# Will this change to a Trainium2 kernel pass its check?

The kernel runs 4 model parts in a row (aimv2, gmlpb, mamba370, rnnt) on the 8 cores of one Trainium2 chip. It is written with Tile and Bass and kept as a source tree under src/, which a build step joins into one file. The check builds it, runs it in the instruction-level simulator with the race detector on, and compares the outputs with a reference. The source before the change passes.

## The change

~~~diff
--- a/src/aimv2/dense.py
+++ b/src/aimv2/dense.py
@@ -9,7 +9,7 @@
 from src.gmlpb.loads import constants
 from src.mamba370 import weights
 EARLY = 4
-ISSUE = {1: "down01", 2: "win1", 4: "win2", 5: "down10"}
+ISSUE = {1: "win2", 2: "wout1"}
 def dense(k):
     nc = k.nc
     with section(k, "aimv2_dense"):
@@ -20,14 +20,14 @@
                 offset.row_sum(k, sums, 4 * h + c)
             k.stream.release(f"wp{h}", *sums.at[f"WS{4 * h + 3}"])
         diagonal = offset.diagonal(k, sums)
-        k.stream.issue("wzv")
+        k.stream.issue("down00")
         rows = constants(k, k.io[0])
         own.last_sums()
         own.sums(0)
         own.last_root()
         c = own.sums(1)
         k.pe.hold(nc.sync, c)
-        k.stream.issue("wpg")
+        k.stream.issue("down02")
         ready = [own.last_turn(k.bank[6])]
         own.root()
         for lane, c in ready:
@@ -35,15 +35,12 @@
         gate_up.ahead(k, 0, (k.bank[0], k.bank[1]))
         ready += own.turn((k.bank[7], k.bank[6]))
         gate_up.ahead(k, 1, (k.bank[2], k.bank[3]))
-        k.stream.take(nc.vector)
         nc.scalar.preload_act_table_set(SILU)
         def behind(g):
             if g in ISSUE:
                 k.stream.issue(ISSUE[g])
             if g == 1:
-                weights.halves(k)
-            if 2 <= g <= 4:
-                weights.fold(k, g - 2)
+                weights.half_taps(k)
         ready = gate_up.gate_up(k, ready, behind)
         nc.scalar.preload_act_table_set(LN_EXP)
         k.act(nc.scalar.activation(k["hf"][:], k["spread"][:, vectors.A_LOG], ACT.Exp))
@@ -79,7 +76,7 @@
         pairs = (k.bank[6], k.bank[4]), seconds[0:2]
         sums = gate_up.later(k, 0, pairs[0])
         k.pe.hold(nc.sync, sums[1])
-        k.stream.issue("wout1")
+        k.stream.issue("down10")
         gelued = list(dense_in.gelu_first(k, counts, banks))
         k.act.hold(nc.tensor, done[1])
         gate_up.later(k, 1, pairs[1], 0, EARLY)
--- a/src/common/vectors.py
+++ b/src/common/vectors.py
@@ -17,7 +17,7 @@
     "prow": (RECV + 8704, [128, 768], BF16),
     "hf": (CONST + 4352, [128, 4], F32),
     "h0": (CONST + 1664, [SEQ, 512], BF16),
-    "ghalf": (CONST + 4640, [128, 4], F32),
+    "arrived": (CONST + 4640, [1, 4], F32),
 }
 def column(k, name, n):
     return k["cols"][:, FIRST[name]:FIRST[name] + n]
--- a/src/gmlpb/dense_out.py
+++ b/src/gmlpb/dense_out.py
@@ -1,9 +1,10 @@
 from src.aimv2 import gate_up
-from src.aimv2.down import first_part, rest_out, rest_sums
+from src.aimv2.down import first_part
 from src.common.dims import ABC, ALU, LN_EXP
-from src.common.pe import Feed, warm
+from src.common.pe import warm
 from src.common.section import behind, finished, section
-from src.gmlpb.spatial import FIRST, LOADED
+from src.gmlpb.spatial import FIRST
+from src.mamba370 import weights
 from src.mamba370.own import norm_in, turned
 from src.rnnt import drive, loop
 def dense_out(k):
@@ -12,6 +13,7 @@
         nc.scalar.preload_act_table_set(LN_EXP)
         prod, y, out = k["prod"], k["y1"], k.bank[4]
         u, row = k["uT"], slice(96, 97)
+        gains = weights.gains(k)
         k.stream.ready(nc.tensor, "wout0", "wout1")
         nc.tensor.matmul(out[0:ABC, :], k["ones"][row, 0:ABC], k["brow"][row, 0:512], start=True, stop=False)
         for g in range(3):
@@ -22,6 +24,10 @@
                 for i in range(2):
                     half = slice(64 * i, 64 * i + 64)
                     dve.hold(nc.tensor, dve(nc.vector.tensor_tensor(prod[half, tiles], k["recv3_1"][half].rearrange("p (j i) t -> p i j t", i=2)[:, i], u[half, tiles], ALU.mult)))
+            if g == 0:
+                dve.hold(nc.sync)
+                k.stream.issue("wzv")
+                k.stream.take(nc.vector)
             for t in range(4 * g, 4 * g + 4):
                 mm = nc.tensor.matmul(out[0:ABC, :], prod[:, t, :], k[f"wout{t // 6}"][:, t % 6, :], start=False, stop=t == 11)
         c = pe(mm)
@@ -38,18 +44,30 @@
         finished(k, "y1T", (k.act, copied))
         multiplied = gate_up.later_mul(k, 1, (k.bank[5], k.bank[7]))
         finished(k, "hid", (dve, multiplied))
+        k.pool.hold(nc.tensor, gains)
+        vector, scalar = (nc.vector, dve), (nc.scalar, k.act)
+        folded = weights.fold(k, "pg", (k.bank[2], k.bank[4]), (scalar, vector))
+        dve.hold(nc.tensor, sent)
+        folded.append(weights.fold_dt(k, k.bank[0], *scalar))
+        k.stream.release("wpg", pe, pe.n)
+        dve.hold(nc.tensor, multiplied)
+        folded += weights.fold(k, "val", (k.bank[5], k.bank[7]), (scalar, vector))
         dve.hold(nc.vector, multiplied)
         first_part(k, k.bank[FIRST], summed)
+        for lane, c in folded[0:2]:
+            lane.hold(nc.tensor, c)
+        folded += weights.fold(k, "z", (k.bank[2], k.bank[4]), (scalar, scalar))
+        k.stream.release("wzv", pe, pe.n)
+        finished(k, "gdiag", (pe, pe.n))
+        finished(k, "wf", *folded)
         loop.first(k, k.bank[3])
         drive.bias_columns(k)
-        dve.hold(nc.tensor, multiplied)
-        rest = Feed(rest_sums(k, k.bank[2], 0, LOADED))
-        rest.drain()
         summed = pe.n
-        last = warm(k, k.bank[4], 1)
+        last = warm(k, k.bank[6], 1)
         k.pool(nc.gpsimd.memset(k["pre"][:, :, 0:4], 0.0))
-        rest_out(k, k.bank[2], summed, "x1_1")
-        finished(k, [f"bank{b}" for b in (0, 1, 2, 3, 5, FIRST, 7)], (pe, summed), (dve, dve.n), (k.act, copied))
-        finished(k, "bank4", (pe, last))
+        for b, at in zip((2, 4, 0, 5, 7, 2, 4), folded, strict=True):
+            finished(k, f"bank{b}", (pe, summed), at)
+        finished(k, ["bank1", "bank3"], (pe, summed), (dve, dve.n), (k.act, copied))
+        finished(k, "bank6", (pe, last), (dve, dve.n))
         behind(k)
 
--- a/src/mamba370/loads.py
+++ b/src/mamba370/loads.py
@@ -10,6 +10,6 @@
     return lambda k: [(ALL, k.ins["mamba370_w_o"][1024 * h:1024 * h + 1024, 0:512].rearrange("(k p) n -> p k n", p=128))]
 def _own(k):
     return [(ALL, k.ins["mamba370_w_o"][bass.ds(k.core * 256, 256), 512:1024].rearrange("(f p) n -> p f n", p=128))]
-W_IN = [("wzv", [128, 2, 8, 256], _zv), ("wpg", [128, 8, 260], _pg), ("wf", [128, 4, 772], None)]
+W_IN = [("wpg", [128, 8, 260], _pg), ("wzv", [128, 2, 8, 256], _zv), ("wf", [128, 4, 772], None)]
 W_OUT = [*[(f"mwo{h}", [128, 8, 512], _out(h)) for h in range(2)], ("mwos", [128, 2, 512], _own)]
 
--- a/src/mamba370/plan.py
+++ b/src/mamba370/plan.py
@@ -3,6 +3,7 @@
 from src.common.dims import AB, BF16, CORES, F32
 from src.mamba370.config import DIM, T
 PLAN = {
+    "gdiag": (W + 59136, [128, 8, 128], BF16),
     "dtap": (W + 41856, [128, 16, 128], BF16),
     "dskip": (W + 45952, [128, 2, 128], BF16),
     "hn": (W + 16896, [AB, 512], BF16),
--- a/src/mamba370/sequence.py
+++ b/src/mamba370/sequence.py
@@ -109,7 +109,7 @@
             part.out(t, *(act if t % 2 else dve))
         k.pe.hold(nc.sync, opened)
         k.stream.issue("rin1")
-        left.take(6)
+        left.take(7)
         finished(k, ["bank3", "bank4", "bank6"], (k.pe, opened))
         finished(k, "bank0", (k.pe, k.pe.n))
         for t, b in enumerate((5, 1, 2, 7)):
--- a/src/mamba370/weights.py
+++ b/src/mamba370/weights.py
@@ -1,22 +1,37 @@
 from src.common.dims import ALU
 from src.common.vectors import SKIP, column
-def halves(k):
+PARTS = {"z": 0, "val": 256, "pg": 512}
+def half_taps(k):
     taps = column(k, "taps", 16)
     k.dve.hold(k.nc.vector)
     k.dve(k.nc.vector.tensor_scalar(taps, taps, 0.5, None, ALU.mult))
-    k.dve(k.nc.vector.tensor_scalar(k["ghalf"][:], column(k, "mamba370_g_a", 8)[:, 4:8], 0.5, None, ALU.mult))
-def fold(k, part):
-    nc, dve, wf, cols = k.nc, k.dve, k["wf"], column(k, "mamba370_g_a", 8)
-    name, src, n = ("wpg", k["wpg"], 260) if part == 2 else ("wzv", k["wzv"][:, part], 256)
-    k.stream.ready(nc.vector, name)
-    lo, g, half = 256 * part, k["ghalf"][:] if part == 0 else cols[:, 4:8], (0.5, ALU.mult) if part == 0 else (None,)
+def gains(k):
+    shape, g = [128, 8, 128], column(k, "mamba370_g_a", 8)
+    return k.pool(k.nc.gpsimd.tensor_tensor(k["gdiag"][:], k["ident"][:].unsqueeze(1).to_broadcast(shape), g.unsqueeze(2).to_broadcast(shape), ALU.mult))
+def _source(k, part):
+    return ("wpg", k["wpg"]) if part == "pg" else ("wzv", k["wzv"][:, part == "val"])
+def _copy(k, out, src, engine, lane, scale):
+    if engine is k.nc.scalar:
+        return lane, lane(engine.mul(out, src, scale))
+    return lane, lane(engine.tensor_scalar(out, src, scale, None, ALU.mult))
+def fold(k, part, banks, engines):
+    nc, out, lo = k.nc, [], PARTS[part]
+    name, src = _source(k, part)
+    k.stream.ready(nc.tensor, name)
+    for n, (bank, at) in enumerate(zip(banks, engines, strict=True)):
+        for i in range(2):
+            for half in (2 * n + i, 2 * n + i + 4):
+                last = nc.tensor.matmul(bank[:, 256 * i:256 * i + 256], k["gdiag"][:, half, :], src[:, half, 0:256], start=half < 4, stop=half >= 4)
+        k.pe.hold(at[0], k.pe(last))
+        out.append(_copy(k, k["wf"][:, 2 * n:2 * n + 2, lo:lo + 256], bank[:].rearrange("p (i f) -> p i f", i=2), *at, 0.5 if part == "z" else 1.0))
+    return out
+def fold_dt(k, bank, engine, lane):
+    nc = k.nc
     for kt in range(4):
-        last = nc.vector.tensor_scalar(wf[:, kt, lo:lo + n], src[:, kt, 0:n], cols[:, kt:kt + 1], half[0], ALU.mult, *half[1:])
-    dve(last)
-    dve.hold(nc.vector)
-    for kt in range(4):
-        last = nc.vector.scalar_tensor_tensor(wf[:, kt, lo:lo + n], src[:, kt + 4, 0:n], g[:, kt:kt + 1], wf[:, kt, lo:lo + n], ALU.mult, ALU.add)
-    k.stream.release(name, dve, dve(last), last=part > 0)
+        for half in (kt, kt + 4):
+            last = nc.tensor.matmul(bank[:, 4 * kt:4 * kt + 4], k["gdiag"][:, half, :], k["wpg"][:, half, 256:260], start=half < 4, stop=half >= 4)
+    k.pe.hold(engine, k.pe(last))
+    return _copy(k, k["wf"][:, :, 768:772], bank[:, 0:16].rearrange("p (t h) -> p t h", t=4), engine, lane, 1.0)
 def tap_diagonals(k):
     nc = k.nc
     for j in range(16):
--- a/src/rnnt/last.py
+++ b/src/rnnt/last.py
@@ -2,16 +2,15 @@
 from src.common.dims import LN_EXP, SIGMOID
 from src.common.pe import Feed
 from src.common.section import behind, finished, section
-from src.gmlpb.spatial import LOADED
 from src.mamba370 import own
 from src.rnnt import drive, loop, mlp
 LOADS = {0: "rup0", 2: "rup1", 3: "rdn0", 5: "rdn1"}
-FIRST = (2, 1, 0, 0, 0, 0, 0, 0, 0, 0)
-REST = (0, 0, 1, 1, 1, 0, 1, 1, 1, 1)
+FIRST = (1, 1, 0, 0, 0, 0, 0, 0, 0, 0)
+REST = (1, 1, 1, 1, 1, 1, 1, 1, 1, 2)
 def last(k):
     nc = k.nc
     with section(k, "last"):
-        rest = Feed(rest_sums(k, k.bank[5], LOADED, 22))
+        rest = Feed(rest_sums(k, k.bank[5], 0, 22))
         padded = k.pool(nc.gpsimd.memset(k["trC"][:], 0.0))
         gained = own.gained(k)
         product = Feed(own.w_out(k, gained, k.bank[2]))
--- a/src/schedule.py
+++ b/src/schedule.py
@@ -10,17 +10,17 @@
 from src.mamba370.sequence import sequence
 from src.rnnt.last import last
 from src.rnnt import loads as rnnt_loads
-LOADS = [*gmlpb_loads.POSITION, *aimv2_loads.FIRST, *mamba_loads.W_IN, *aimv2_loads.DOWN[0],
-         *gmlpb_loads.W_IN, gmlpb_loads.W_OUT[0], aimv2_loads.DOWN[1][0], gmlpb_loads.W_OUT[1], aimv2_loads.DOWN[1][1], mamba_loads.W_OUT[2], aimv2_loads.DOWN[1][2],
+LOADS = [*gmlpb_loads.POSITION, *aimv2_loads.FIRST, *aimv2_loads.DOWN[0], *gmlpb_loads.W_IN, *gmlpb_loads.W_OUT, aimv2_loads.DOWN[1][0],
+         *mamba_loads.W_IN, aimv2_loads.DOWN[1][1], mamba_loads.W_OUT[2], aimv2_loads.DOWN[1][2],
          *mamba_loads.W_OUT[:2], *rnnt_loads.GATES[2:], *rnnt_loads.GATES[:2], *rnnt_loads.DENSE]
 SLOT = [*range(14), 1,
         0, 2, 3,
-        4, 5, 6,
-        7, 0, 2, 14,
-        8, 10, 9,
-        0, 11, 13, 12,
-        2, 7, 1, 14,
-        10, 3, 13, 12, 0]
+        4, 5, 6, 14, 7,
+        8, 9, 4, 5,
+        6, 10, 11,
+        12, 13,
+        1, 7, 14, 9,
+        10, 5, 13, 12, 4]
 def run(k):
     attention(k)
     turn = "R e S t -> S e R t"
@@ -31,11 +31,11 @@
     exchange.send(k, *[(k[f"recv3_{q}"][:], k[f"send3_{q}"][:], "R f S t -> S f R t") for q in range(2)])
     dense_out(k)
     exchange.send(k, (k["recv4"][:], k["send4"][:], "R p q l -> S p R q l"))
-    arrived = k.nc.gpsimd.tensor_copy(k["ghalf"][0:1, 0:1], k["recv4"][0:1, 0, 0, 0:1])
+    arrived = k.nc.gpsimd.tensor_copy(k["arrived"][0:1, 0:1], k["recv4"][0:1, 0, 0, 0:1])
     early = outputs.gather_early(k, arrived)
     sequence(k)
     exchange.send(k, *[(k[f"recv5_{f}"][:], k[f"send5_{f}"][:], "R p S l -> S p R l") for f in range(2)])
-    arrived = k.nc.gpsimd.tensor_copy(k["ghalf"][0:1, 1:2], k["recv5_1"][0:1, 0, 0:1])
+    arrived = k.nc.gpsimd.tensor_copy(k["arrived"][0:1, 1:2], k["recv5_1"][0:1, 0, 0:1])
     with k.tc.issue_after(arrived.ins):
         exchange.send(k, *[(k[f"recvb_{i}"][:], k[f"sendb_{i}"][:], "R p S q l -> S p R q l") for i in range(2)])
     outputs.store_early(k, *early)
~~~

## Review

The diff reorders LOADS and changes SLOT in src/schedule.py and moves the Mamba weight folding from the Vector engine in dense to matmuls in dense_out. Starting from the hunk in src/gmlpb/dense_out.py: what does the whole section look like before the change, which banks does each statement use, and what waits already stand ahead of them?

~~~text
$ cat -n src/gmlpb/dense_out.py | sed -n '1,60p'
1	from src.aimv2 import gate_up
2	from src.aimv2.down import first_part, rest_out, rest_sums
3	from src.common.dims import ABC, ALU, LN_EXP
4	from src.common.pe import Feed, warm
5	from src.common.section import behind, finished, section
6	from src.gmlpb.spatial import FIRST, LOADED
7	from src.mamba370.own import norm_in, turned
8	from src.rnnt import drive, loop
9	def dense_out(k):
10	    nc, pe, dve = k.nc, k.pe, k.dve
11	    with section(k, "gmlpb_out"):
12	        nc.scalar.preload_act_table_set(LN_EXP)
13	        prod, y, out = k["prod"], k["y1"], k.bank[4]
14	        u, row = k["uT"], slice(96, 97)
15	        k.stream.ready(nc.tensor, "wout0", "wout1")
16	        nc.tensor.matmul(out[0:ABC, :], k["ones"][row, 0:ABC], k["brow"][row, 0:512], start=True, stop=False)
17	        for g in range(3):
18	            tiles = slice(4 * g, 4 * g + 4)
19	            if g < 2:
20	                dve.hold(nc.tensor, dve(nc.vector.tensor_tensor(prod[:, tiles], k["recv3_0"][:, tiles], u[:, tiles], ALU.mult)))
21	            else:
22	                for i in range(2):
23	                    half = slice(64 * i, 64 * i + 64)
24	                    dve.hold(nc.tensor, dve(nc.vector.tensor_tensor(prod[half, tiles], k["recv3_1"][half].rearrange("p (j i) t -> p i j t", i=2)[:, i], u[half, tiles], ALU.mult)))
25	            for t in range(4 * g, 4 * g + 4):
26	                mm = nc.tensor.matmul(out[0:ABC, :], prod[:, t, :], k[f"wout{t // 6}"][:, t % 6, :], start=False, stop=t == 11)
27	        c = pe(mm)
28	        for h in range(2):
29	            k.stream.release(f"wout{h}", pe, c)
30	        pe.hold(nc.vector, c)
31	        added = dve(nc.vector.tensor_tensor(y[:], out[0:ABC, :], k["y0_0"][:, 0:512], ALU.add))
32	        finished(k, "y1", (dve, added))
33	        k.first.drain()
34	        summed = pe.n
35	        sent = norm_in(k, added, k.bank[0])
36	        finished(k, "send4", (dve, sent))
37	        copied = turned(k, added, k.bank[1])
38	        finished(k, "y1T", (k.act, copied))
39	        multiplied = gate_up.later_mul(k, 1, (k.bank[5], k.bank[7]))
40	        finished(k, "hid", (dve, multiplied))
41	        dve.hold(nc.vector, multiplied)
42	        first_part(k, k.bank[FIRST], summed)
43	        loop.first(k, k.bank[3])
44	        drive.bias_columns(k)
45	        dve.hold(nc.tensor, multiplied)
46	        rest = Feed(rest_sums(k, k.bank[2], 0, LOADED))
47	        rest.drain()
48	        summed = pe.n
49	        last = warm(k, k.bank[4], 1)
50	        k.pool(nc.gpsimd.memset(k["pre"][:, :, 0:4], 0.0))
51	        rest_out(k, k.bank[2], summed, "x1_1")
52	        finished(k, [f"bank{b}" for b in (0, 1, 2, 3, 5, FIRST, 7)], (pe, summed), (dve, dve.n), (k.act, copied))
53	        finished(k, "bank4", (pe, last))
54	        behind(k)
~~~

The section uses bank4 for the output sum, bank0 for norm_in, bank1 for turned, banks 5 and 7 for later_mul and k.bank[FIRST] for first_part; k.first.drain() stands at line 33. FIRST and LOADED are imported from src/gmlpb/spatial.py. Which bank is FIRST, and what does k.first hold?

~~~text
$ cat -n src/gmlpb/spatial.py | sed -n '1,70p'
1	from src.aimv2 import gate_up
2	from src.aimv2.dense import EARLY
3	from src.aimv2.down import first_pieces
4	from src.common.dims import ALU
5	from src.common.pe import Feed
6	from src.common.section import behind, finished, section
7	from src.gmlpb.config import RUNS, parts
8	BANKS = (0, 3, 1, 2)
9	FIRST = 6
10	LOADED = 8
11	def spatial(k):
12	    nc, pe = k.nc, k.pe
13	    with section(k, "gmlpb_spatial"):
14	        recv, wposT = k["recv2"], k["wposT"]
15	        copied = []
16	        for q in range(2):
17	            for th in range(2):
18	                ps = k.bank[BANKS[2 * q + th]]
19	                for r in range(RUNS):
20	                    for rows, cols in parts(q):
21	                        mm = nc.tensor.matmul(ps[rows, 0:384], recv[:, r, cols], wposT[:, r, 384 * th:384 * th + 384], start=r == 0, stop=r == RUNS - 1)
22	                pe.hold(nc.vector, pe(mm))
23	                out, off = (t.rearrange("p (c t) -> p c t", c=4) for t in (ps[:, 0:384], k["goff"][:, q, 384 * th:384 * th + 384]))
24	                copied.append((k.dve, k.dve(nc.vector.scalar_tensor_tensor(k[f"send3_{q}"][:, 4 * th:4 * th + 4, :], out, k["ucols"][:, 12 + q:13 + q], off, ALU.mult, ALU.add))))
25	        for q in range(2):
26	            finished(k, f"send3_{q}", copied[2 * q + 1])
27	        for b, c in zip(BANKS, copied):
28	            finished(k, f"bank{b}", c)
29	        pair = (k.bank[5], k.bank[7])
30	        sums = gate_up.later(k, 1, pair, EARLY)
31	        gate_up.later_tanh(k, 1, pair[0], sums[0])
32	        k.first = Feed(first_pieces(k, 1, k.bank[FIRST], 0, LOADED))
33	        k.first.take(3)
34	        finished(k, f"bank{FIRST}", (pe, sums[1]))
35	        behind(k)
~~~

The section text shows that dense_out imports first_part, rest_out and rest_sums from src/aimv2/down.py, and the diff drops two of them and starts rest_sums at 0 in src/rnnt/last.py. Which down tiles do first_sums and rest_sums read, and in what order?

~~~text
$ cat -n src/aimv2/down.py | sed -n '1,60p'
1	from src.common.dims import ABC, ALU, D
2	from src.common.pe import Feed
3	from src.common.section import finished
4	TILES = 22
5	def first_pieces(k, n, bank, lo=0, hi=TILES, cols=slice(0, 512), late=(TILES, 0)):
6	    nc = k.nc
7	    for f in range(lo, hi):
8	        if f == late[0]:
9	            k.dve.hold(nc.tensor, late[1])
10	        k.stream.ready(nc.tensor, f"down{n}{f // 8}")
11	        last = nc.tensor.matmul(bank[0:ABC, cols], k["hid"][:, f, 0:ABC], k[f"down{n}{f // 8}"][:, f % 8, cols], start=f == lo, stop=f == hi - 1)
12	        if f == hi - 1:
13	            k.pe(last)
14	        yield
15	def first_sums(k, *args, **kwargs):
16	    Feed(first_pieces(k, *args, **kwargs)).drain()
17	    return k.pe.n
18	def first_part(k, bank, count):
19	    k.pe.hold(k.nc.vector, count)
20	    finished(k, ["x1_0", "x1p"], (k.dve, k.dve(k.nc.vector.tensor_tensor(k["x1p"][:], bank[0:ABC, :], k["x1_0"][:, 512:1024], ALU.add))))
21	def first_out(k, n, bank, cols=slice(0, 512), count=None):
22	    k.pe.hold(k.nc.vector, count)
23	    place = slice(512 * n + cols.start, 512 * n + cols.stop)
24	    x = k["x1p"][:, cols] if n else k["x1_0"][:, place]
25	    c = k.dve(k.nc.vector.tensor_tensor(k["y0_0"][:, place], bank[0:ABC, cols], x, ALU.add))
26	    finished(k, "y0_0", (k.dve, c))
27	    return c
28	def rest_sums(k, bank, lo, hi):
29	    nc = k.nc
30	    for f in range(lo, hi):
31	        for n in range(2):
32	            k.stream.ready(nc.tensor, f"down{n}{f // 8}")
33	            last = nc.tensor.matmul(bank[D * n:D * n + D, :], k["hid"][:, f, ABC:ABC + D], k[f"down{n}{f // 8}"][:, f % 8, :], start=f == lo, stop=f == hi - 1)
34	        if f == hi - 1:
35	            k.pe(last)
36	        if f % 2:
37	            yield
38	def release(k, *pieces):
39	    for j in pieces:
40	        for n in range(2):
41	            k.stream.release(f"down{n}{j}", k.pe, k.pe.n)
42	def rest_out(k, bank, count, name):
43	    k.pe.hold(k.nc.vector, count)
44	    finished(k, name, (k.dve, k.dve(k.nc.vector.tensor_tensor(k[name][:], bank[:], k["x1_1"][:], ALU.add))))
~~~

The diff changes LOADS and SLOT in src/schedule.py together with the places of issue. Where over the whole of src/ does the stream class live, and where is each issue, take, ready and release of a stream made?

~~~text
$ grep -rnE 'stream\.(issue|take|ready|release)|left\.take|class Stream|class Feed|SLOT|stream =' src
src/main.py:25:    k.stream = Stream(k, schedule.LOADS, schedule.SLOT)
src/aimv2/down.py:10:        k.stream.ready(nc.tensor, f"down{n}{f // 8}")
src/aimv2/down.py:32:            k.stream.ready(nc.tensor, f"down{n}{f // 8}")
src/aimv2/down.py:41:            k.stream.release(f"down{n}{j}", k.pe, k.pe.n)
src/aimv2/project.py:12:            k.stream.ready(nc.tensor, f"wo{h // 4}")
src/aimv2/project.py:28:                k.stream.release(f"wo{j}", k.pe, c)
src/aimv2/dense.py:21:            k.stream.release(f"wp{h}", *sums.at[f"WS{4 * h + 3}"])
src/aimv2/dense.py:23:        k.stream.issue("wzv")
src/aimv2/dense.py:30:        k.stream.issue("wpg")
src/aimv2/dense.py:38:        k.stream.take(nc.vector)
src/aimv2/dense.py:42:                k.stream.issue(ISSUE[g])
src/aimv2/dense.py:82:        k.stream.issue("wout1")
src/aimv2/attention.py:60:        k.stream.issue("wo0")
src/aimv2/attention.py:62:        k.stream.issue("up2")
src/aimv2/attention.py:104:        k.stream.issue("gate3")
src/aimv2/gate_up.py:20:            k.stream.ready(k.nc.tensor, name)
src/aimv2/gate_up.py:28:                k.stream.release(f"{m}{f // 4}", k.pe, k.pe.n)
src/aimv2/gate_up.py:30:                k.stream.release("gu5", k.pe, k.pe.n)
src/schedule.py:16:SLOT = [*range(14), 1,
src/common/arena.py:9:SLOT = 8 * KB
src/common/arena.py:10:SLOTS = 14
src/common/arena.py:11:EXTRA = RING + SLOT * SLOTS
src/common/stream.py:1:from src.common.arena import RING, SLOT, SLOTS
src/common/stream.py:4:class Stream:
src/common/stream.py:7:        self.lane = [Lane(k.tc, f"slot{s}") for s in range(SLOTS + 1)]
src/common/stream.py:24:        return self.k.place(name, RING + SLOT * s, shape)
src/common/pe.py:18:class Feed:
src/gmlpb/dense_in.py:31:        k.stream.ready(nc.tensor, name)
src/gmlpb/dense_in.py:53:            k.stream.ready(nc.tensor, *[name for name, *_ in pieces])
src/gmlpb/dense_in.py:61:        k.stream.release(f"win{j}", pe, pe.n)
src/gmlpb/plan.py:1:from src.common.arena import CONST, EXTRA, RECV, RING, SLOT
src/gmlpb/plan.py:5:WPP = [*(RING + 13 * SLOT + 1536 * i for i in range(4)), *(EXTRA + 1536 * i for i in range(4))]
src/gmlpb/dense_out.py:15:        k.stream.ready(nc.tensor, "wout0", "wout1")
src/gmlpb/dense_out.py:29:            k.stream.release(f"wout{h}", pe, c)
src/gmlpb/offset.py:6:    k.stream.ready(nc.scalar, name)
src/gmlpb/position.py:7:        k.stream.ready(g, name)
src/mamba370/partial.py:13:        k.stream.ready(g, "mwos")
src/mamba370/sequence.py:22:        k.stream.issue("rin0")
src/mamba370/sequence.py:74:        k.stream.release("wf", k.pe, k.pe.n)
src/mamba370/sequence.py:94:        left.take(3)
(57 lines in all)
~~~

FIRST is bank 6 and LOADED is 8; first_pieces and rest_sums call k.stream.ready for each down piece, and rest_sums now starts at 0 in src/rnnt/last.py. The grep named src/common/stream.py line 4 as the home of Stream. How do issue, take, ready and release work there, and what happens to a load whose predecessor is not yet released?

~~~text
$ cat -n src/common/stream.py | sed -n '1,80p'
1	from src.common.arena import RING, SLOT, SLOTS
2	from src.common.lanes import Lane
3	from src.common.section import finished
4	class Stream:
5	    def __init__(self, k, loads, slots):
6	        self.k, self.loads, self.next = k, loads, 0
7	        self.lane = [Lane(k.tc, f"slot{s}") for s in range(SLOTS + 1)]
8	        self.slot = {load[0]: s for load, s in zip(loads, slots, strict=True)}
9	        self.holder, self.freed = {}, set()
10	        self.credit, self.arrival = {}, {}
11	        k.lanes += self.lane
12	        k.loose |= set(self.lane)
13	    def restart(self):
14	        self.credit, self.arrival = {}, {}
15	    def take(self, engine):
16	        name, shape, _ = self.loads[self.next]
17	        s = self.slot[name]
18	        old = self.holder.get(s)
19	        assert old is None or old in self.freed, f"{name} would overwrite {old}, which is still in use"
20	        for lane, count in self.credit.pop(s, ()):
21	            lane.hold(engine, count)
22	        self.holder[s] = name
23	        self.next += 1
24	        return self.k.place(name, RING + SLOT * s, shape)
25	    def issue(self, upto):
26	        k = self.k
27	        while upto not in self.holder.values() or self.holder[self.slot[upto]] != upto:
28	            name, _, parts = self.loads[self.next]
29	            t, lane = self.take(k.nc.sync), self.lane[self.slot[name]]
30	            for where, src in parts(k):
31	                lane.dma(k.nc.sync.dma_start(out=t[where], in_=src))
32	            self.arrival[name] = lane.n
33	            finished(k, name, (lane, lane.n))
34	    def ready(self, engine, *names):
35	        for name in names:
36	            if name in self.arrival:
37	                self.lane[self.slot[name]].hold(engine, self.arrival[name])
38	    def release(self, name, lane, count, last=True, also=()):
39	        s = self.slot[name]
40	        arrived = [(self.lane[s], self.arrival[name])] if name in self.arrival else []
41	        finished(self.k, name, *arrived, (lane, count), *also)
42	        if last:
43	            self.credit[s] = ((lane, count), *also)
44	            self.freed.add(name)
~~~

Stream.take asserts that the old holder of the slot was released, holds the engine on its credit, and restart clears credit and arrival; wf is taken with no DMA. Which names make up the load lists that src/schedule.py places, who calls restart, and which other lines issue, take or release a load by name?

~~~text
$ grep -rnE '^(POSITION|FIRST|DOWN|W_IN|W_OUT|GATES|DENSE|UP|GU|W|REST|RING|CONST|RECV|LATE|EXTRA|WORK|SEND|KB) *=|restart\(|W \+ |left = |release\(k|stream\.(issue|release|take)\("r|take\(nc|EXTRA \+|RING \+' src
src/aimv2/down.py:38:def release(k, *pieces):
src/aimv2/norm.py:14:            s.take(nc.vector, "squares", f"SQ{i}")
src/aimv2/norm.py:18:            s.take(nc.scalar, "junk", f"SQ{i}")
src/aimv2/norm.py:28:        s.take(nc.vector, f"xn{i % XN}", f"T{i}")
src/aimv2/norm.py:33:        s.take(nc.tensor, i % 2, f"D{i}")
src/aimv2/plan.py:8:    "wqkv": (W + 20480, [128, 3, 8, 128], BF16),
src/aimv2/plan.py:9:    "qT": (W + 26624, [128, T], BF16),
src/aimv2/plan.py:10:    "kT": (W + 29184, [128, T], BF16),
src/aimv2/plan.py:11:    "v": (W + 31744, [128, 10, 128], BF16),
src/aimv2/plan.py:12:    "garows": (W + 34400, [128, 8], BF16),
src/aimv2/plan.py:13:    "ga": (W + 34400 + 256, [128, 8], F32),
src/aimv2/plan.py:14:    "stats1": (W + 34688, [128, 2, 16], F32),
src/aimv2/plan.py:15:    "junk": (W + 34816, [128, DIM], BF16),
src/aimv2/plan.py:16:    "squares": (W + 31744, [128, DIM], BF16),
src/aimv2/plan.py:17:    **{f"xn{i}": (W + 36864 + 2048 * i, [128, DIM], BF16) for i in range(XN)},
src/aimv2/plan.py:18:    **{f"xt{i}": (W + 45056 + 2048 * i, [128, DIM], BF16) for i in range(TILES)},
src/aimv2/plan.py:19:    **{f"p{i}": (W + 36864 + 2560 * i, [128, T], BF16) for i in range(NP)},
src/aimv2/plan.py:20:    **{f"pT{i}": (W + 45056 + 2560 * i, [128, TILES, 128], BF16) for i in range(NT)},
src/aimv2/plan.py:21:    "diag": (W + 52736, [128, 4, 128], BF16),
src/aimv2/plan.py:22:    "rb": (W + 53760, [128, 512], F32),
src/aimv2/plan.py:24:    "send1b": (EXTRA + 6144, [128, 8, D], BF16),
src/aimv2/plan.py:32:    "x1_1": (W + 4096, [128, 512], F32),
src/aimv2/plan.py:33:    "h2_0": (W + 6144, [ABC, DIM], BF16),
src/aimv2/plan.py:34:    "h2_1": (W + 8192, [128, 512], BF16),
src/aimv2/plan.py:35:    "h2T": (W + 9216, [128, 8, OWN], BF16),
src/aimv2/plan.py:36:    "y0_0": (W + 12352, [ABC, DIM], BF16),
src/aimv2/plan.py:37:    "y0_1": (W + 14400, [128, 512], BF16),
src/aimv2/plan.py:38:    "stats2": (W + 15424, [128, 16], F32),
src/aimv2/plan.py:39:    "hid": (W + 32768, [128, 22, OWN], BF16),
src/aimv2/plan.py:40:    "sg0": (W + 39808, [128, 3, OWN], BF16),
src/aimv2/plan.py:41:    "sg1": (W + 40768, [128, 3, OWN], BF16),
src/aimv2/plan.py:42:    "x1p": (W + 39808, [ABC, 512], F32),
src/aimv2/plan.py:43:    "dth": (W + 6144, [128, 5, D], BF16),
src/aimv2/plan.py:44:    "dpart": (W + 39808, [128, 5, D], F32),
src/aimv2/plan.py:45:    "xo_0": (W + 59136, [ABC, DIM], BF16),
src/aimv2/plan.py:46:    "xo_1": (W + 61184, [128, 512], BF16),
src/aimv2/dense.py:38:        k.stream.take(nc.vector)
src/aimv2/loads.py:10:FIRST = [(f"wo{j}", [128, 4, 1024], _cols("aimv2_w_o", 0, 1024, 512 * j, 512 * j + 512)) for j in range(2)]
src/aimv2/loads.py:14:DOWN = [[(f"down{n}{j}", [128, 8, 512], _down(n, j, cnt)) for j, cnt in enumerate((8, 8, 6))] for n in range(2)]
src/aimv2/attend.py:34:            s.take(nc.scalar, f"p{t % NP}", f"T{t}_1")
(140 lines in all)
~~~

The list named src/aimv2/plan.py lines 45 and 46, where xo_0 starts at W + 59136, exactly the offset of the new gdiag of 8*128*2 = 2048 bytes, and aimv2/loads.py for DOWN; restart callers were cut off. Hazards to close: gdiag's memory, slot order and releases, bank reuse in dense_out, the down sums dropped from dense_out. Who else lies at W + 56000 and above, and what are the other load lists and restart callers?

~~~text
$ grep -rnE '\(W \+ (5[3-9]|6[0-9])[0-9]{3}|\(RING|\(EXTRA|^(POSITION|W_IN|W_OUT|GATES|DENSE|W|RING|LATE|EXTRA|CONST) *=|restart\(|left =|release\("?(rin|win|mwo|rup|rdn|gu|wpos)|\.release\(name|release\(f"|down\.release|def place' src
src/aimv2/down.py:41:            k.stream.release(f"down{n}{j}", k.pe, k.pe.n)
src/aimv2/project.py:28:                k.stream.release(f"wo{j}", k.pe, c)
src/aimv2/plan.py:22:    "rb": (W + 53760, [128, 512], F32),
src/aimv2/plan.py:24:    "send1b": (EXTRA + 6144, [128, 8, D], BF16),
src/aimv2/plan.py:45:    "xo_0": (W + 59136, [ABC, DIM], BF16),
src/aimv2/plan.py:46:    "xo_1": (W + 61184, [128, 512], BF16),
src/aimv2/dense.py:21:            k.stream.release(f"wp{h}", *sums.at[f"WS{4 * h + 3}"])
src/aimv2/attend.py:85:    def place(self, b):
src/aimv2/gate_up.py:28:                k.stream.release(f"{m}{f // 4}", k.pe, k.pe.n)
src/aimv2/gate_up.py:30:                k.stream.release("gu5", k.pe, k.pe.n)
src/common/section.py:5:        lane.restart()
src/common/section.py:6:    k.stream.restart()
src/common/kit.py:26:    def place(self, name, offset, shape, dtype=BF16):
src/common/arena.py:5:CONST = 0
src/common/arena.py:8:RING = 86 * KB
src/common/arena.py:11:EXTRA = RING + SLOT * SLOTS
src/common/arena.py:18:    def place(self, name, offset, shape, dtype=BF16):
src/common/stream.py:13:    def restart(self):
src/common/lanes.py:4:    def restart(self):
src/gmlpb/dense_in.py:61:        k.stream.release(f"win{j}", pe, pe.n)
src/gmlpb/plan.py:5:WPP = [*(RING + 13 * SLOT + 1536 * i for i in range(4)), *(EXTRA + 1536 * i for i in range(4))]
src/gmlpb/plan.py:12:    "wdiag": (W + 62720, [ABC + 1, CORES, ABC], BF16),
src/gmlpb/plan.py:19:    "send3_1": (W + 54432, [128, CORES, ABC], BF16),
src/gmlpb/plan.py:20:    "prod": (W + 55968, [128, TILES, ABC], BF16),
src/gmlpb/plan.py:21:    "gvn": (W + 59040, [ABC, HALF], BF16),
src/gmlpb/plan.py:22:    "uT": (W + 62112, [128, TILES, ABC], BF16),
src/gmlpb/dense_out.py:29:            k.stream.release(f"wout{h}", pe, c)
src/gmlpb/loads.py:23:POSITION = [(f"wp{h}", [ABC, 4, T], _w_pos(h)) for h in range(2)]
src/gmlpb/loads.py:24:W_IN = [(f"win{j}", [128, 4, 1024], _w_in(j)) for j in (1, 2, 0)]
src/gmlpb/loads.py:25:W_OUT = [(f"wout{h}", [128, 6, DIM], _w_out(h)) for h in range(2)]
src/mamba370/sequence.py:93:        k.first = left = Feed(first_pieces(k, 1, bank[0], LOADED))
src/mamba370/sequence.py:126:        k.stream.release("mwos", *s.at["Y3"])
src/mamba370/plan.py:11:    "mstats": (W + 64896, [128, 8], F32),
src/mamba370/plan.py:24:    "gt": (W + 54144, [128, 1280], BF16),
src/mamba370/plan.py:25:    "fd0": (W + 56704, [128, 1280], BF16),
src/mamba370/plan.py:27:    "lt0": (W + 59264, [128, 1280], BF16),
src/mamba370/plan.py:28:    "lt1": (W + 61824, [128, 1280], BF16),
src/mamba370/plan.py:35:    "send5_0": (EXTRA + 6144, [128, CORES, AB], BF16),
src/mamba370/plan.py:36:    "send5_1": (EXTRA + 7168, [128, CORES, AB], BF16),
src/mamba370/own.py:48:                        k.stream.release(f"mwo{h}", k.pe, k.pe.n)
(62 lines in all)
~~~

The list put gvn at W + 59040 and lt0 at W + 59264 around gdiag, and left restart to src/common/section.py. The dense_out hunk moves warm from bank4 to bank6, which is FIRST and is read on Vector by first_part at src/aimv2/down.py line 20. That is a bank hazard: what does warm write, and does it make Tensor wait for Vector?

~~~text
$ cat -n src/common/pe.py | sed -n '1,50p'
1	from src.common.dims import ALU, BF16
2	def mm(k, out, lhsT, rhs, start, stop=False):
3	    return k.nc.tensor.matmul(out, lhsT, rhs, start=start, stop=stop, skip_group_check=True)
4	def flip(k, bank, src, n, tiles, width=128):
5	    step = 1024 // tiles
6	    ps = bank[:].bitcast(BF16).rearrange("p (t n) -> p t n", n=step)
7	    for t in range(tiles):
8	        last = k.nc.tensor.transpose(ps[0:width, t, 0:n], src[:, width * t:width * t + width], k["ident"][0:n, 0:n])
9	    return ps[0:width, :, 0:n], k.pe(last)
10	def flip_out(k, out, view, count, cols=None):
11	    k.pe.hold(k.nc.vector, count)
12	    if cols is None:
13	        return k.dve(k.nc.vector.tensor_copy(out, view))
14	    tiles = view.shape[1]
15	    for t in range(tiles):
16	        c = k.dve(k.nc.vector.tensor_scalar(out[:, t, :], view[:, t, :], cols[:, t:t + 1], cols[:, tiles + t:tiles + t + 1], ALU.mult, ALU.add))
17	    return c
18	class Feed:
19	    def __init__(self, *pieces):
20	        self.queue = list(pieces)
21	    def add(self, *pieces):
22	        self.queue += pieces
23	    def take(self, n=1):
24	        for i in range(n):
25	            while self.queue:
26	                try:
27	                    next(self.queue[0])
28	                    break
29	                except StopIteration:
30	                    self.queue.pop(0)
31	            else:
32	                return i
33	        return n
34	    def drain(self):
35	        while self.take():
36	            pass
37	def warm(k, bank, n, columns=512):
38	    for _ in range(n):
39	        last = k.nc.tensor.matmul(bank[:, 0:columns], k["ones"][:], k["ones"][:, 0:1].to_broadcast([128, columns]), start=True, stop=True)
40	    return k.pe(last)
~~~

warm at src/common/pe.py lines 37 to 40 writes all 512 columns of the bank with no hold. Between first_part and warm the diff leaves the holds on folded[0:2] and fold z, fold val having gone before, plus loop.first(k, bank3) and drive.bias_columns. Does either of these hold Tensor on a Vector count taken after first_part?

~~~text
$ grep -rnE 'def |hold\(|bank\[|matmul|LOADED|stream|ready|rest|^(GATES|DENSE)|\[128, |dve\(' src/rnnt
src/rnnt/drive.py:4:GATES = (("r", 0, 3), ("n", 2, 4), ("z", 1, 6))
src/rnnt/drive.py:5:def sums(k, bank):
src/rnnt/drive.py:6:    return k.bank[bank][:, 0:4 * A].rearrange("p (t a) -> p t a", t=4)
src/rnnt/drive.py:7:def biases(k, names):
src/rnnt/drive.py:10:            mm(k, sums(k, bank), k["ident"][:], k["rbias"][:, 4 * gate:4 * gate + 4].unsqueeze(2).to_broadcast([128, 4, A]), True)
src/rnnt/drive.py:11:def bias_columns(k):
src/rnnt/drive.py:12:    return k.dve(k.nc.vector.tensor_copy(k["rbias"][:], column(k, "rnnt_b_in", 12)))
src/rnnt/drive.py:13:def drive(k, ready):
src/rnnt/drive.py:15:    k.stream.ready(nc.tensor, "rin0", "rin1")
src/rnnt/drive.py:16:    k.dve.hold(nc.tensor, ready)
src/rnnt/drive.py:25:        k.stream.release(f"rin{h}", pe, pe.n)
src/rnnt/last.py:1:from src.aimv2.down import first_out, release, rest_out, rest_sums
src/rnnt/last.py:5:from src.gmlpb.spatial import LOADED
src/rnnt/last.py:11:def last(k):
src/rnnt/last.py:14:        rest = Feed(rest_sums(k, k.bank[5], LOADED, 22))
src/rnnt/last.py:17:        product = Feed(own.w_out(k, gained, k.bank[2]))
src/rnnt/last.py:19:        own.squares(k, gained, 0, k.bank[1])
src/rnnt/last.py:21:        scale = own.scale(k, own.squares(k, gained, 1, k.bank[1]), k.bank[1])
src/rnnt/last.py:26:        ready = own.add(k, scale, k.bank[2], summed, "y2T0")
src/rnnt/last.py:27:        driven = drive.drive(k, ready)
src/rnnt/last.py:28:        k.pool.hold(nc.vector, padded)
src/rnnt/last.py:30:        def between(i):
src/rnnt/last.py:32:                k.pe.hold(nc.sync)
src/rnnt/last.py:33:                k.stream.issue(LOADS[i])
src/rnnt/last.py:35:                at["rows"] = own.rows(k, at.get("second", ready), k.bank[2], f"y2T{i // 7}")
src/rnnt/last.py:37:                at["sums"] = own.add_up(k, i - 5, k.bank[1])
src/rnnt/last.py:42:            rest.take(REST[i])
src/rnnt/last.py:44:                at["rest"] = k.pe.n
src/rnnt/last.py:47:                mlp.early(k, ready)
src/rnnt/last.py:48:        def after(i):
src/rnnt/last.py:50:                own.rows_out(k, at["rows"], k.bank[2], i // 7)
src/rnnt/last.py:52:                first_out(k, 1, k.bank[0], count=at["first"])
src/rnnt/last.py:54:                at["second"] = own.add(k, scale, k.bank[1], at["sums"], "y2T1")
src/rnnt/last.py:56:                rest_out(k, k.bank[5], at["rest"], "y0_1")
src/rnnt/loop.py:6:def _sums(k, bank, i):
src/rnnt/loop.py:8:        return k.bank[N][:, 4 * A + 4 * SEQ * i:4 * A + 4 * SEQ * (i + 1)].rearrange("p (t b) -> p t b", t=4)
src/rnnt/loop.py:10:def _slot(t, i):
src/rnnt/loop.py:12:def _back(k, bank, gate, state, i):
src/rnnt/loop.py:18:def first(k, bank):
src/rnnt/loop.py:21:    k.pe.hold(nc.vector, c)
(143 lines in all)
~~~

drive.bias_columns is one Vector copy with no hold; the pattern showed loop.first beginning at src/rnnt/loop.py line 18 and a hold of Vector on a Tensor count at line 21, but the list was cut there. Does the rest of loop.first make Tensor wait for any Vector count, so that warm on bank6 would be ordered after first_part?

~~~text
$ cat -n src/rnnt/loop.py | sed -n '1,50p'
1	from src.common.dims import A, ACT, ALU, SEQ, STEPS
2	from src.common.pe import flip, mm
3	from src.rnnt import drive
4	R, N, Z = 3, 4, 6
5	BACK = ((R, 0), (N, 2), (Z, 1))
6	def _sums(k, bank, i):
7	    if bank == N:
8	        return k.bank[N][:, 4 * A + 4 * SEQ * i:4 * A + 4 * SEQ * (i + 1)].rearrange("p (t b) -> p t b", t=4)
9	    return _slot(drive.sums(k, bank), i)
10	def _slot(t, i):
11	    return t[:, :, SEQ * i:SEQ * i + SEQ]
12	def _back(k, bank, gate, state, i):
13	    out = _sums(k, bank, i)
14	    for t in range(4):
15	        for kt in range(4):
16	            last = mm(k, out[:, t], k[f"rback{kt // 2}"][:, kt % 2, gate, 128 * t:128 * t + 128], state[:, kt, :], False, kt == 3)
17	    return k.pe(last)
18	def first(k, bank):
19	    nc, dve = k.nc, k.dve
20	    view, c = flip(k, bank, k["h0"][:], SEQ, 4)
21	    k.pe.hold(nc.vector, c)
22	    dve(nc.vector.tensor_copy(k["h0T"][:], view))
23	    return dve(nc.vector.tensor_copy(k["state0"][:], view))
24	def early(k, *banks):
25	    k.stream.ready(k.nc.tensor, "rback0", "rback1")
26	    for bank, gate in BACK:
27	        if bank in banks:
28	            _back(k, bank, gate, k["h0T"], 0)
29	def loop(k, driven, between, after):
30	    nc, pe, act, dve = k.nc, k.pe, k.act, k.dve
31	    rg, zg, ng, rn, rn2, gap, part = (k[n] for n in ("rg", "zg", "ng", "rn", "rn2", "gap", "part"))
32	    done, moved = {R: driven["r"], N: driven["n"], Z: driven["z"]}, 0
33	    for i in range(STEPS):
34	        old, new = k[f"state{i % 2}"], k[f"state{1 - i % 2}"]
35	        if i:
36	            dve.hold(nc.tensor, moved)
37	            done = {bank: _back(k, bank, gate, _slot(k["trC"], i - 1), i) for bank, gate in BACK}
38	        pe.hold(nc.scalar, done[R])
39	        c = act(nc.scalar.activation(rg[:], _sums(k, R, i), ACT.Sigmoid))
40	        act.hold(nc.vector, c)
41	        pe.hold(nc.vector, done[N])
42	        dve(nc.vector.tensor_tensor(rn[:], rg[:], _sums(k, N, i), ALU.mult))
43	        dve.hold(nc.vector)
44	        c = dve(nc.vector.tensor_tensor(rn2[:], rn[:], _slot(drive.sums(k, N), i), ALU.add))
45	        dve.hold(nc.scalar, c)
46	        c = act(nc.scalar.activation(ng[:], rn2[:], ACT.Tanh))
47	        pe.hold(nc.scalar, done[Z])
48	        read = act(nc.scalar.activation(zg[:], _sums(k, Z, i), ACT.Sigmoid))
49	        act.hold(nc.vector, c)
50	        dve(nc.vector.tensor_tensor(gap[:], old[:], ng[:], ALU.subtract))
~~~

loop.first flips h0 on Tensor and holds Vector on that count; lines 18 to 23 hold Tensor on nothing. Whether bank6 stays unordered now rests on what hold does and whether anything else orders accesses inside a section. From the imports of src/common/stream.py: how does Lane in src/common/lanes.py turn a hold into a wait, and what does it do with the largest count?

~~~text
$ cat -n src/common/lanes.py | sed -n '1,60p'
1	class Lane:
2	    def __init__(self, tc, name):
3	        self.sem, self.n, self.seen = tc.alloc_semaphore(name), 0, {}
4	    def restart(self):
5	        self.n, self.seen = 0, {}
6	    def __call__(self, inst, by=1):
7	        inst.then_inc(self.sem, by)
8	        self.n += by
9	        return self.n
10	    def dma(self, inst):
11	        return self(inst, 16)
12	    def hold(self, engine, count=None):
13	        count = self.n if count is None else count
14	        if count > self.seen.get(engine.engine, 0):
15	            engine.wait_ge(self.sem, count)
16	            self.seen[engine.engine] = count
17	class Ring:
18	    def __init__(self, items):
19	        self.items, self.turn = list(items), -1
20	        self.credit = [None] * len(self.items)
21	    def take(self, *engines):
22	        self.turn += 1
23	        credit = self.credit[self.turn % len(self.items)]
24	        for lane, count in credit or ():
25	            for engine in engines:
26	                lane.hold(engine, count)
27	        return self.items[self.turn % len(self.items)]
28	    def give(self, *credit):
29	        self.credit[self.turn % len(self.items)] = credit
30	class Steps:
31	    def __init__(self, k):
32	        self.k, self.at, self.reader = k, {}, {}
33	    def need(self, engine, *names):
34	        for name in names:
35	            lane, count = self.at[name]
36	            lane.hold(engine, count)
37	    def mark(self, name, lane, inst):
38	        self.at[name] = (lane, lane(inst))
39	    def take(self, engine, buffer, reader):
40	        if buffer in self.reader:
41	            self.need(engine, self.reader[buffer])
42	        self.reader[buffer] = reader
~~~

The earlier list named src/common/section.py lines 5 and 6 as the place where lanes and stream are restarted. The remaining doubt on bank6 is whether a section adds waits by itself between Tensor and Vector accesses to one bank. What do section, finished and behind do there?

~~~text
$ cat -n src/common/section.py | sed -n '1,60p'
1	from contextlib import contextmanager
2	@contextmanager
3	def section(k, name):
4	    for lane in k.lanes:
5	        lane.restart()
6	    k.stream.restart()
7	    k.used, k.early, done = {}, {}, {}
8	    with k.tc.tile_critical(name=name, done=done):
9	        yield
10	        ends = [(lane, lane.n) for lane in k.lanes if lane.n and lane not in k.loose]
11	        for tensor_name, tensor in k.used.items():
12	            for lane, count in k.early.get(tensor_name, ends):
13	                done.setdefault((lane.sem, count), []).append(tensor[:])
14	        for lane in k.lanes:
15	            if lane.n:
16	                done.setdefault((lane.sem, lane.n), [])
17	    k.used = None
18	def finished(k, names, *at):
19	    last = {}
20	    for lane, count in at:
21	        last[lane] = max(count, last.get(lane, 0))
22	    at = tuple(last.items())
23	    for n in [names] if isinstance(names, str) else names:
24	        k.early[n] = at
25	def behind(k):
26	    t = k["scrap"]
27	    k.dve(k.nc.vector.memset(t[0:1, 0:1], 0.0))
28	    k.act(k.nc.scalar.copy(t[32:33, 0:1], k["eps"][32:33, :]))
29	    if k.pool.n:
30	        k.pool.hold(k.nc.gpsimd)
31	        k.pool(k.nc.gpsimd.memset(t[64:65, 0:1], 0.0))
~~~

Lane.hold waits only for the count it is given, and section adds no wait of its own in the lines read; it records ends for the tile_critical block. Bank6 therefore has no wait between first_part and warm. Still open are the slot table, the load lists, wf, gdiag at W + 59136 and the readers of the down pieces. What does the check report?

## Verdict

1. The change folds the Mamba weights on Tensor in dense_out and moves warm from bank4 to bank6.
2. Bank6 is FIRST (src/gmlpb/spatial.py line 9). first_part reads it on Vector (src/aimv2/down.py line 20), after Tensor's sums and after later_mul's count.
3. Before, warm wrote bank4. Its Vector reader is line 31 of src/gmlpb/dense_out.py, so bank6 was not overwritten in this section after first_part.
4. Now warm writes all 512 columns of bank6 (src/common/pe.py line 39) with no hold. The holds of Tensor after first_part are folded[0:2], whose Vector count was taken before first_part, and stream.ready for wzv, a load. loop.first and bias_columns hold Tensor on nothing (src/rnnt/loop.py lines 18-23, src/rnnt/drive.py lines 11-12). The fold's k.pe.hold makes the copying engine wait for Tensor, the wrong direction.
5. Lane.hold waits for exactly its count (src/common/lanes.py lines 12-16), and the only hold in src/common/section.py is that of Pool on its own lane in behind (line 30); none there is of Tensor. The finished entry for bank6 concerns later sections.
6. Banks 2 and 4 for fold z are closed: folded[0:2] holds Tensor on the Scalar and Vector copies of pg.
7. Open: the slots of SLOT, wf in slot 5, gdiag against gvn (W + 59040), lt0 and xo_0, and rest_sums from 0. None was shown to fail; the unordered write of bank6 weighs most.

Forecast: data race.

## The check

~~~text
tile_stack_aimv2_gmlpb_mamba370_rnnt.py: 51 modules, 2299 lines
E   concourse.bass_interp.WorkerRaceCondition: Worker process crashed during simulation: 1 (exit code 1), 2 (exit code 1), 3 (exit code 1), 4 (exit code 1), 5 (exit code 1), 6 (exit code 1), 7 (exit code 1), 8 (exit code 1)
E   Worker 1 raised bass_rust.PsumBankConflict: PSUM bank conflict (core 0): DVE READ(bank6) and the earlier PE WRITE(bank6) both use PSUM bank 6, partitions 0-31, and nothing orders them: the earlier instruction is PE instruction #1413 and engine DVE is only synchronized with PE instructions through #1400. Two engines may not access one 2048-byte PSUM bank within the same 32-partition quadrant at the same time, reads included and whether or not their bytes overlap (here partitions 0-127 on PE and 0-95 on DVE): the bank is one single-ported RAM per partition and the hardware does not arbitrate. On trn2 the NEFF runs to completion and NRT reports TRAINIUM_NC_ERROR_TYPE_PSUM_COLLISION (NRT_EXEC_COMPLETED_WITH_ERR, code 1004), a colliding read can return corrupted data and a colliding Activation or DVE write is mostly dropped; measured for every pairing of a PE write, an Activation read or write and a DVE read or write in one block, clean across quadrants and across banks. Order the two with a semaphore wait, or put them on different banks. (neuron-cc's scheduler fences such pairs, in a
E   Prior Instruction I-2723 :  PE Matmult out=[dt.float32@bank6_set:[[512, 128], [1, 512]]] in=[dt.bfloat16@timed_kernel/ones_99_set:[[128, 128], [0, 512]], dt.bfloat16@timed_kernel/ones_99_set:[[128, 128], [1, 128]]] start_tensor_calc=True stop_tensor_calc=True tile_size=(128, 128) tile_position=(0, 0)  update:S[pe]++1 layer=timed_kernel
E   Current Instruction I-2697 : DVE TensorTensor wait:S[dve]>=149 out=[dt.float32@timed_kernel/x1p_2696_set:[[512, 96], [1, 512]]] in=[dt.float32@bank6_set:[[512, 96], [1, 512]], dt.float32@timed_kernel/x1_0_1449_set+512:[[1024, 96], [1, 512]]] op=AluOpType.add  update:S[dve]++1 layer=timed_kernel
E   Prior WRITE AP: PhysicalAccessPattern(ap=[[512, 128], [1, 512]], offset=0, dtype=dt.float32, dynamic_ap_info=None, memref='bank6', memsetref='bank6_set', shape_register=None, bass_ap=None)
E   Current READ AP: PhysicalAccessPattern(ap=[[512, 96], [1, 512]], offset=0, dtype=dt.float32, dynamic_ap_info=None, memref='bank6', memsetref='bank6_set', shape_register=None, bass_ap=None)
E   Prior Instruction Traceback:
E     File "test_sim_stack_aimv2_gmlpb_mamba370_rnnt.py", line 1161, in test_tile_stack_aimv2_gmlpb_mamba370_rnnt
E       _rtest()
E     File "test_sim_stack_aimv2_gmlpb_mamba370_rnnt.py", line 867, in test_tile_stack_aimv2_gmlpb_mamba370_rnnt
E       _ret = tile_stack_aimv2_gmlpb_mamba370_rnnt_kernel(tc, ins, outs)
E     File "src/main.py:26, in tile_stack_aimv2_gmlpb_mamba370_rnnt_kernel
E       schedule__run(k)
E     File "src/schedule.py:32, in schedule__run
E       gmlpb_dense_out__dense_out(k)
E     File "src/gmlpb/dense_out.py:66, in gmlpb_dense_out__dense_out
E       last = common_pe__warm(k, k.bank[6], 1)
E     File "src/common/pe.py:39, in common_pe__warm
E       last = k.nc.tensor.matmul(bank[:, 0:columns], k["ones"][:], k["ones"][:, 0:1].to_broadcast([128, columns]), start=True, stop=True)
E   Current Instruction Traceback:
E     File "test_sim_stack_aimv2_gmlpb_mamba370_rnnt.py", line 1161, in test_tile_stack_aimv2_gmlpb_mamba370_rnnt
E       _rtest()
E     File "test_sim_stack_aimv2_gmlpb_mamba370_rnnt.py", line 867, in test_tile_stack_aimv2_gmlpb_mamba370_rnnt
E       _ret = tile_stack_aimv2_gmlpb_mamba370_rnnt_kernel(tc, ins, outs)
E     File "src/main.py:26, in tile_stack_aimv2_gmlpb_mamba370_rnnt_kernel
E       schedule__run(k)
E     File "src/schedule.py:32, in schedule__run
E       gmlpb_dense_out__dense_out(k)
E     File "src/gmlpb/dense_out.py:56, in gmlpb_dense_out__dense_out
E       aimv2_down__first_part(k, k.bank[gmlpb_spatial__FIRST], summed)
E     File "src/aimv2/down.py:20, in aimv2_down__first_part
E       common_section__finished(k, ["x1_0", "x1p"], (k.dve, k.dve(k.nc.vector.tensor_tensor(k["x1p"][:], bank[0:common_dims__ABC, :], k["x1_0"][:, 512:1024], common_dims__ALU.add))))
E   (The other workers' errors are in this exception's `raised`, and on stderr.)
1 failed
~~~

## Finding the cause

The check reports a PSUM bank conflict on bank6: warm at src/gmlpb/dense_out.py line 66 against the Vector read of first_part at line 56, as the verdict weighed. Does one hold of Tensor on Vector before warm cure it, and does the run then show anything further among the hazards left open?

The message names a PSUM bank conflict on bank 6: the matmul of warm (src/common/pe.py line 39, called at src/gmlpb/dense_out.py line 66) writes the bank, and the tensor_tensor of first_part (src/aimv2/down.py line 20, called at line 56) reads it on DVE, with nothing between them. DVE is synchronized with PE only through instruction 1400, while the warm matmul is 1413. Tensor does not wait for the count of first_part: the hold on folded[0:2] takes Vector's count of the pg copy, which comes before first_part, and loop.first holds only Vector. The line of the change that set it off is the one that moves warm from k.bank[4] to k.bank[6]; bank 6 is FIRST, the source of first_part.

~~~diff
--- a/src/gmlpb/dense_out.py
+++ b/src/gmlpb/dense_out.py
@@ -63,6 +63,7 @@
         loop.first(k, k.bank[3])
         drive.bias_columns(k)
         summed = pe.n
+        dve.hold(nc.tensor)
         last = warm(k, k.bank[6], 1)
         k.pool(nc.gpsimd.memset(k["pre"][:, :, 0:4], 0.0))
         for b, at in zip((2, 4, 0, 5, 7, 2, 4), folded, strict=True):
~~~

Tensor waits for Vector's latest count, which includes first_part, before warm writes bank6, so the bank conflict should go away. No cycle is expected, because the Vector instructions before it wait on Tensor counts made earlier. The kernel likely passes, though slots, wf and gdiag were not fully traced.

~~~text
tile_stack_aimv2_gmlpb_mamba370_rnnt.py: 51 modules, 2300 lines
Relative error of output 0 in the simulator: 3.613e-03
Relative error of output 1 in the simulator: 5.555e-03
Relative error of output 2 in the simulator: 7.331e-03
Relative error of output 3 in the simulator: 8.584e-03
1 passed
~~~

## Why

In src/gmlpb/dense_out.py the change moves warm from bank4 to bank6, which is FIRST, the bank that first_part reads on Vector (src/aimv2/down.py line 20). The matmul of warm writes bank6, and Tensor had waited for no Vector count that covers first_part: the hold on folded[0:2] uses an earlier one. Adding only dve.hold(nc.tensor) before warm made the kernel pass, which bears this out. The verdict found the missing order but slipped in its kind: it forecast a data race, and the check raised PsumBankConflict for bank 6. In these versions of dense_out, warm held where Tensor had first waited for a Vector count at or after the Vector read of its bank (multiplied for bank4, the added hold for bank6), and failed where it had not.

Read before the verdict: src/gmlpb/dense_out.py:1-60, src/gmlpb/spatial.py:1-70, src/aimv2/down.py:1-60, src/common/stream.py:1-80, src/common/pe.py:1-50, src/rnnt/loop.py:1-50, src/common/lanes.py:1-60, src/common/section.py:1-60.
